# Will this change to a Trainium2 kernel pass its check?

The kernel runs 4 model parts in a row (deberta, vae, musicgen, opt350) on the 8 cores of one Trainium2 chip. It is written with Tile and Bass and kept as a source tree under src/, which a build step joins into one file. The check builds it, runs it in the instruction-level simulator with the race detector on, and compares the outputs with a reference. The source before the change passes.

## The change

~~~diff
--- a/src/deberta/ffn.py
+++ b/src/deberta/ffn.py
@@ -75,7 +75,7 @@
             ready.append(residual(k, s, m, bank, "b_down", d.x1, d))
         s.pe.last(*d.w_down, *d.hid)
         squared = square(k, s, d.work, d.sq, PARTS, centre(k, s, d.z, d.zb, d.work, 6, ready, PARTS))
-        dve.after(*deviation(k, s, d.sq, d.stat[:], 7, PARTS, squared, lambda: keep_warm(k, 5, 11)))
+        dve.after(*deviation(k, s, d.sq, d.stat[:], 7, PARTS, squared, lambda: keep_warm(k, 5, 20)))
         c, y = own(d.work[:]), own(d.y0T[:])
         spread = own(d.stat[:].unsqueeze(1)).to_broadcast([128, 2, *c.shape[2:]])
         rooted = [dve.up(nc.vector.tensor_tensor(c[:, b:b + 2], c[:, b:b + 2], spread, ALU.mult)) for b in (0, 2)]
--- a/src/musicgen/attention.py
+++ b/src/musicgen/attention.py
@@ -73,7 +73,7 @@
         s.act.last(m.hT, m.small, k.mp.cols, k.consts.eps, k.arena.psum, m.kT, m.s, m.p, m.soft)
 def to_memory(k, m):
     with k.sections.open("m_cross") as s:
-        keep_warm(k, 7, 12)
+        keep_warm(k, 7, 4)
         ready = normed(k, s, m, "c", project_out(k, s, m.got[0], m.w["o"], 12))
         kept = list(project(k, s, m, ready, ((4, "cq", m.qT, False),)))
         attend(k, s, m, m.ckT, m.cv, m.mix[1], False, kept)
--- a/src/schedule.py
+++ b/src/schedule.py
@@ -21,7 +21,7 @@
 from src.opt350 import layer as opt350
 from src.opt350.config import VECTORS as OPT_VECTORS
 from src.opt350.plan import Plan as OptPlan
-from src.vae import conv, edges
+from src.vae import conv, edges, fuse
 from src.vae import layer as vae
 from src.vae import output as vae_output
 from src.vae.config import VECTORS as VAE_VECTORS
@@ -52,19 +52,25 @@
         for p in (k.vp, k.mp, k.op):
             p.turn(7)
         turn_back.finish(k, d)
+        fuse.first(k, e)
+        turn_back.turn(k, d)
         k.stream.hold(e.norms[0].got[:])
         musicgen.load(k, m, "o")
     def second():
         k.stream.hold(e.norms[1].got[:])
-        opt350.load(k, o, "k_past", "v_past")
+        opt350.load(k, o, "k_past")
     def third():
         k.stream.hold(e.got_x[:])
-        musicgen.load(k, m, "co", "up", "down")
+        musicgen.load(k, m, "co")
+        opt350.load(k, o, "v_past")
+        musicgen.load(k, m, "up")
     return first, second, third
 def beside_musicgen(k, d, m, o, only):
     def first():
+        memory.keys_and_values(k, m)
         opt_attention.turn_keys(k, o, 0)
         k.stream.hold(m.got[0][:])
+        musicgen.load(k, m, "down")
         opt350.load(k, o, "up")
     def second():
         opt_attention.turn_keys(k, o, 1)
@@ -98,8 +104,6 @@
         vae.run(k, e, d.y0T, beside_vae(k, d, e, m, o))
         opt_attention.clear(k, o)
         only = dict(cond=nc.sync.partition_id() == 0)
-        turn_back.turn(k, d)
-        memory.keys_and_values(k, m)
         opt_attention.turn_keys(k, o, 2)
         k.stream.hold(e.rows[:])
         opt350.load(k, o, "q", "k", "v", "o")
--- a/src/vae/layer.py
+++ b/src/vae/layer.py
@@ -16,7 +16,6 @@
         x.gather_each(4, lambda r: got[0][:, r, :], v.norms[0].pay[:])
         tables.load(k, tables.SILU)
         beside[0]()
-        fuse.first(k, v)
         conv.prepare(k, v)
         conv.first(k, v, y0T)
         x.gather(0, got[1][:], v.norms[1].pay[:])
~~~

## Review

The change moves fuse.first, turn_back.turn and memory.keys_and_values and reorders weight loads in src/schedule.py. What do lines 1 to 80 of src/schedule.py look like before the change?

~~~text
$ cat -n src/schedule.py | sed -n '1,80p'
1	from contextlib import ExitStack
2	from src.common import tables
3	from src.common.arena import Arena
4	from src.common.consts import Consts
5	from src.common.map import PARAMS
6	from src.common.params import Params
7	from src.common.section import Sections
8	from src.common.stream import Stream
9	from src.common.warm import keep_warm
10	from src.deberta import layer as deberta
11	from src.deberta import load as deberta_load
12	from src.deberta import turn_back
13	from src.deberta.config import VECTORS as DEBERTA_VECTORS
14	from src.deberta.plan import Plan as DebertaPlan
15	from src.musicgen import memory
16	from src.musicgen import layer as musicgen
17	from src.musicgen import output as musicgen_output
18	from src.musicgen.config import VECTORS as MUSICGEN_VECTORS
19	from src.musicgen.plan import Plan as MusicgenPlan
20	from src.opt350 import attention as opt_attention
21	from src.opt350 import layer as opt350
22	from src.opt350.config import VECTORS as OPT_VECTORS
23	from src.opt350.plan import Plan as OptPlan
24	from src.vae import conv, edges
25	from src.vae import layer as vae
26	from src.vae import output as vae_output
27	from src.vae.config import VECTORS as VAE_VECTORS
28	from src.vae.plan import Plan as VaePlan
29	class Kernel:
30	    def __init__(self, tc, ins, outs, stack):
31	        self.tc, self.nc, self.ins, self.outs = tc, tc.nc, ins, outs
32	        self.arena = Arena(tc, stack)
33	        self.consts = Consts(self.nc, self.arena, 0)
34	        self.sections = Sections(tc, self.nc, self.arena.psum)
35	        self.stream = Stream(tc, self.nc.sync, "stream", 12)
36	        self.start = Stream(tc, self.nc.scalar, "start", 5)
37	        self.side = Stream(tc, self.nc.gpsimd, "side", 4)
38	    def read_index(self):
39	        self.rank_g = self.nc.gpsimd.partition_id()
40	        self.parity_g = self.rank_g % 2
41	def params(k, stream, layer, prefix, names, slot):
42	    vectors = [(n, k.ins[prefix + n] if n != "time" else k.ins[prefix + n][0, :]) for n in names]
43	    return Params(k, layer, vectors, PARAMS + 512 * slot, stream)
44	def small_loads(k):
45	    k.consts.load_rest(k.stream)
46	    k.vp = params(k, k.stream, "v", "vae_", VAE_VECTORS, 1)
47	    k.mp = params(k, k.stream, "m", "musicgen_", MUSICGEN_VECTORS, 2)
48	    k.op = params(k, k.stream, "o", "opt350_", OPT_VECTORS, 3)
49	def beside_vae(k, d, e, m, o):
50	    def first():
51	        k.consts.cast()
52	        for p in (k.vp, k.mp, k.op):
53	            p.turn(7)
54	        turn_back.finish(k, d)
55	        k.stream.hold(e.norms[0].got[:])
56	        musicgen.load(k, m, "o")
57	    def second():
58	        k.stream.hold(e.norms[1].got[:])
59	        opt350.load(k, o, "k_past", "v_past")
60	    def third():
61	        k.stream.hold(e.got_x[:])
62	        musicgen.load(k, m, "co", "up", "down")
63	    return first, second, third
64	def beside_musicgen(k, d, m, o, only):
65	    def first():
66	        opt_attention.turn_keys(k, o, 0)
67	        k.stream.hold(m.got[0][:])
68	        opt350.load(k, o, "up")
69	    def second():
70	        opt_attention.turn_keys(k, o, 1)
71	        k.stream.hold(m.got[1][:])
72	        deberta.store_output(k, d, only)
73	    def third():
74	        k.stream.hold(m.got_tail[:])
75	        opt350.load(k, o, "down")
76	    return first, second, third
77	def last_stores(k, m, e, only):
78	    vae_output.store_output(k, e, only)
79	    musicgen_output.store(k, m)
80	def run(tc, ins, outs):
~~~

Lines 49 to 76 show the hooks before the change. What does run do before and after the VAE layer?

~~~text
$ cat -n src/schedule.py | sed -n '80,135p'
80	def run(tc, ins, outs):
81	    with ExitStack() as stack:
82	        stack.enter_context(tc.manual_schedule())
83	        k = Kernel(tc, ins, outs, stack)
84	        nc = k.nc
85	        d, e, m, o = DebertaPlan(k.arena), VaePlan(k.arena), MusicgenPlan(k.arena), OptPlan(k.arena)
86	        k.read_index()
87	        k.consts.load_eye(k.start)
88	        deberta_load.first(k, d)
89	        keep_warm(k, 4, 7, k.consts.ones)
90	        tables.load(k, tables.LN_EXP)
91	        k.dp = params(k, k.side, "d", "deberta_", DEBERTA_VECTORS, 0)
92	        deberta.project_and_mix(k, d, lambda: small_loads(k))
93	        vae.load(k, e, "c1", "c2", *"kvqo")
94	        k.dp.turn(7)
95	        edges.load(k, e)
96	        heads = lambda: musicgen.load(k, m, "mem", "ck", "cv", "q", "k", "v", "cq")
97	        deberta.feed_forward(k, d, heads, conv.tokens, e.norms[0].pay)
98	        vae.run(k, e, d.y0T, beside_vae(k, d, e, m, o))
99	        opt_attention.clear(k, o)
100	        only = dict(cond=nc.sync.partition_id() == 0)
101	        turn_back.turn(k, d)
102	        memory.keys_and_values(k, m)
103	        opt_attention.turn_keys(k, o, 2)
104	        k.stream.hold(e.rows[:])
105	        opt350.load(k, o, "q", "k", "v", "o")
106	        homes = [deberta.home(d), vae_output.home(e)]
107	        musicgen.run(k, m, e.rows, o.xT, homes, beside_musicgen(k, d, m, o, only))
108	        ride = m.y2[:], m.y2_mine[:], "R p c -> S (R p) c"
109	        opt350.run(k, o, lambda: musicgen_output.fold_rows(k, m), ride, lambda: last_stores(k, m, e, only))
~~~

memory.keys_and_values moves into the first MusicGen hook. Where does src/musicgen/layer.py call its first hook, relative to the attention that reads the cross keys?

~~~text
$ cat -n src/musicgen/layer.py | sed -n '1,60p'
1	from src.common.exchange import Exchange
2	from src.musicgen import attention, mlp, output
3	def load(k, m, *names):
4	    for n in names:
5	        if n == "mem":
6	            k.stream.load(m.mem, (m.mem[:], k.ins["musicgen_mem"][:, :]))
7	        else:
8	            k.stream.rows(m.w[n], k.ins["musicgen_w_" + n][:, :])
9	def run(k, m, source, xT, homes, beside):
10	    with Exchange(k, [m.got[0][:], m.got[1][:], m.got_tail[:], m.got_rows[:], *(h[0] for h in homes)], 4 + len(homes)) as x:
11	        attention.to_itself(k, m, source)
12	        x.gather(0, m.got[0][:], m.mix[0][:], hold=True)
13	        x.collect(4, homes[:1])
14	        beside[0]()
15	        attention.to_memory(k, m)
16	        x.gather(1, m.got[1][:], m.mix[1][:], hold=True)
17	        x.collect(5, homes[1:])
18	        beside[1]()
19	        mlp.expand(k, m)
20	        x.gather(2, m.got_tail[:], m.tail[:].rearrange("p a t -> p (a t)"), hold=True)
21	        beside[2]()
22	        mlp.contract(k, m)
23	        x.scatter(3, m.got_rows[:], m.part[:], "R (S p) c -> S (R p) c", p=16)
24	    output.take_tail(k, m, xT)
~~~

What does memory.keys_and_values read, write and release in src/musicgen/memory.py?

~~~text
$ cat -n src/musicgen/memory.py | sed -n '1,60p'
1	from src.common.gemm import accumulate
2	from src.musicgen.config import MB, T
3	def keys_and_values(k, m):
4	    nc = k.nc
5	    with k.sections.open("m_memory") as s:
6	        ps = k.arena.bank_bf(1)[:, 0:MB * T].rearrange("p (a t) -> p a t", t=T)
7	        for a in range(MB):
8	            mm = nc.tensor.transpose(ps[:, a, :], m.mem[:, 128 * a:128 * a + 128], k.consts.eye[:])
9	        s.dve.after(s.pe, s.pe.up(mm))
10	        s.pe.after(s.dve, s.dve.up(nc.vector.tensor_copy(m.memT[:], ps)))
11	        out = k.arena.bank(2)
12	        accumulate(nc, out[:, 0:T], [(m.w["ck"][:, a, :], m.memT[:, a, :]) for a in range(MB)])
13	        s.dve.after(s.pe, s.pe.up(accumulate(nc, out[:, 128:256], [(m.memT[:, a, :], m.w["cv"][:, a, :]) for a in range(MB)])))
14	        s.dve.up(nc.vector.tensor_copy(m.ckT[:], out[:, 0:T]))
15	        s.dve.up(nc.vector.tensor_copy(m.cv[:], out[:, 128:256]))
16	        s.pe.last(m.mem, m.memT, m.w["ck"], m.w["cv"], k.consts.eye, k.arena.psum)
17	        s.dve.last(m.memT, m.ckT, m.cv, k.arena.psum)
~~~

The change puts turn_back.turn after fuse.first and before conv.prepare. What do finish and turn do in src/deberta/turn_back.py, and which tiles do they touch?

~~~text
$ cat -n src/deberta/turn_back.py | sed -n '1,60p'
1	from concourse import mybir
2	from src.deberta.config import HALF, KB
3	from src.deberta.steps import scale_block
4	ALU = mybir.AluOpType
5	def finish(k, d):
6	    nc, first = k.nc, lambda t: t.rearrange("p b (h t) -> p b h t", h=2)[:, :, :, 0:16]
7	    with k.sections.open("d_finish") as s:
8	        c, stat = first(d.work[:, 0:4, :]), first(d.stat[:].unsqueeze(1))
9	        s.dve.up(nc.vector.tensor_tensor(c, c, stat.to_broadcast([128, 4, 2, 16]), ALU.mult))
10	        rest = d.work[:, 4:KB, :]
11	        s.dve.up(nc.vector.tensor_tensor(rest, rest, d.stat[:].unsqueeze(1).to_broadcast(list(rest.shape)), ALU.mult))
12	        s.dve.after(s.dve)
13	        for b in range(KB):
14	            out, value = (first(d.y0T[:])[:, b], c[:, b]) if b < 4 else (d.y0T_rest[:, b - 4, :], d.work[:, b, :])
15	            scale_block(k, s.dve, s.act, out, value, k.dp.col("g_m", b), k.dp.col("b_m", b))
16	        s.dve.last(d.work, d.stat, d.y0T, d.y0T_rest, k.dp.cols)
17	def turn(k, d):
18	    nc, source = k.nc, lambda m: d.y0T[:, m, :] if m < 4 else d.y0T_rest[:, m - 4, :]
19	    with k.sections.open("d_turn_back") as s:
20	        for p in range(2):
21	            ps = k.arena.bank_bf(p)[0:HALF, 0:KB * 128]
22	            for m in range(KB):
23	                mm = nc.tensor.transpose(ps[:, 128 * m:128 * m + 128], source(m)[:, HALF * p:HALF * p + HALF], k.consts.eye[:])
24	            s.act.after(s.pe, s.pe.up(mm))
25	            s.act.up(nc.scalar.copy(d.y0[:, p, :], ps))
26	        s.pe.last(d.y0T, d.y0T_rest, k.arena.psum, k.consts.eye)
27	        s.act.last(d.y0, k.arena.psum)
~~~

How does src/common/arena.py place tiles and banks?

~~~text
$ cat -n src/common/arena.py | sed -n '1,34p'
1	from bisect import bisect
2	from concourse import mybir
3	BF, F32 = mybir.dt.bfloat16, mybir.dt.float32
4	SIZE = 212_800
5	BANK = 512
6	PARTS = (0, 3, 6)
7	class Psum:
8	    def __init__(self):
9	        self.touched = []
10	class Arena:
11	    def __init__(self, tc, stack):
12	        self.nc = tc.nc
13	        self.base = -(-self.nc.sbuf_base // 64) * 64
14	        slack = self.base - self.nc.sbuf_base
15	        stack.enter_context(self.nc.sbuf_tensor("arena", [128, SIZE + slack], mybir.dt.uint8))
16	        ends = (*PARTS[1:], 8)
17	        self.parts = [stack.enter_context(self.nc.psum_tensor(f"psum{a}", [128, (b - a) * BANK], F32)) for a, b in zip(PARTS, ends)]
18	        self.psum = Psum()
19	    def place(self, name, shape, dtype, offset):
20	        width = mybir.dt.size(dtype) if hasattr(mybir.dt, "size") else {BF: 2, F32: 4}[dtype]
21	        for n in shape[1:]:
22	            width *= n
23	        assert offset % 32 == 0 and 0 <= offset and offset + width <= SIZE, (name, offset, width)
24	        return self.nc.alloc_sbuf_tensor_at(name, shape, dtype, offset=self.base + offset)
25	    def part(self, i):
26	        return self.parts[bisect(PARTS, i) - 1]
27	    def bank(self, i, n=1):
28	        assert self.part(i) is self.part(i + n - 1), (i, n)
29	        at = i - PARTS[bisect(PARTS, i) - 1]
30	        if self.part(i) not in self.psum.touched:
31	            self.psum.touched.append(self.part(i))
32	        return self.part(i)[:, at * BANK:(at + n) * BANK]
33	    def bank_bf(self, i, n=1):
34	        return self.bank(i, n).bitcast(BF)
~~~

What do after, up and last do in src/common/section.py?

~~~text
$ cat -n src/common/section.py | sed -n '1,44p'
1	from src.common.arena import Psum
2	ENGINES = ("tensor", "scalar", "vector", "gpsimd", "sync")
3	class Steps:
4	    def __init__(self, engine, sem, done):
5	        self.engine, self.sem, self.done, self.n = engine, sem, done, 0
6	    def up(self, inst, by=1):
7	        inst.then_inc(self.sem, by)
8	        self.n += by
9	        return self.n
10	    def after(self, other, n=None):
11	        if n != 0:
12	            self.engine.wait_ge(other.sem, other.n if n is None else n)
13	    def last(self, *tensors):
14	        assert self.n, "nothing counted yet"
15	        whole = lambda t: t if isinstance(t, Psum) or hasattr(t, "space") and hasattr(t, "ap") and not hasattr(t, "alloc_name") else t[:]
16	        self.done.setdefault((self.sem, self.n), []).extend(map(whole, tensors))
17	class Sections:
18	    def __init__(self, tc, nc, psum, sets=2):
19	        self.tc, self.nc, self.psum, self.turn = tc, nc, psum, 0
20	        self.sets = [{e: tc.alloc_semaphore(f"step_{e}_{i}") for e in ENGINES[:4]} for i in range(sets)]
21	        self.dma = {}
22	    def open(self, name, dma=()):
23	        sems = self.sets[self.turn % len(self.sets)]
24	        self.turn += 1
25	        for d in dma:
26	            if d not in self.dma:
27	                self.dma[d] = self.tc.alloc_semaphore(f"dma_{d}")
28	        return Section(self, name, sems, {d: self.dma[d] for d in dma})
29	class Section:
30	    def __init__(self, owner, name, sems, dma):
31	        self.done, self.psum = {}, owner.psum
32	        self.guard = owner.tc.tile_critical(name=name, done=self.done)
33	        nc = owner.nc
34	        self.pe, self.act, self.dve, self.pool = (Steps(getattr(nc, e), sems[e], self.done) for e in ENGINES[:4])
35	        self.dma = {d: Steps(nc.sync, sem, self.done) for d, sem in dma.items()}
36	    def __enter__(self):
37	        self.guard.__enter__()
38	        self.psum.touched.clear()
39	        return self
40	    def __exit__(self, *error):
41	        parts = [t[:] for t in self.psum.touched]
42	        for listed in self.done.values():
43	            listed[:] = [x for t in listed for x in (parts if isinstance(t, Psum) else [t])]
44	        return self.guard.__exit__(*error)
~~~

Where do the DeBERTa tiles y0T, y0T_rest, y0 and work lie in src/deberta/plan.py?

~~~text
$ cat -n src/deberta/plan.py | sed -n '1,59p'
1	from src.common.arena import BF, F32
2	from src.common.map import DEBERTA_DOWN, DEBERTA_TOKENS, DEBERTA_UP, VAE_WORK
3	from src.deberta.config import HALF, HB, KB, MINE, QUERIES, TOKENS, WINDOW
4	class Plan:
5	    def __init__(self, arena):
6	        at = arena.place
7	        self.w_up = [at(f"d_w_up{i}", [128, KB, 768], BF, DEBERTA_UP + 9_216 * i) for i in range(4)]
8	        self.w_down = [at(f"d_w_down{i}", [128, 6, KB * 128], BF, DEBERTA_DOWN + 9_216 * i) for i in range(4)]
9	        o = DEBERTA_TOKENS
10	        self.xT = at("d_xT", [128, KB, QUERIES], BF, o)
11	        self.k_own = [at(f"d_k_own{i}", [128, 128 * n], BF, o + 7_680 + 1_024 * i) for i, n in enumerate((4, 1))]
12	        self.k2_own = [at("d_k2_own0", [128, 256], BF, o + 8_960), at("d_k2_own1", [64, 128], BF, o + 9_472)]
13	        self.v_own = at("d_v_own", [128, 5, 192], BF, o + 9_728)
14	        self.x_own = at("d_x_own", [HALF, 2, KB * 128], BF, o + 11_648)
15	        self.x = [at(f"d_x{i}", [128, KB * 128], BF, o + 15_360 + 1_536 * i) for i in range(5)]
16	        self.s = [at(f"d_s{i}", [128, TOKENS], F32, o + 15_360 + 5_120 * i) for i in range(2)]
17	        self.p = [at(f"d_p{i}", [128, TOKENS], BF, o + 25_600 + 2_560 * i) for i in range(2)]
18	        o += 30_720
19	        self.w_qkv = [at(f"d_w_{n}", [128, KB, 192], BF, o + 2_304 * i) for i, n in enumerate("qkv")]
20	        o += 6_912
21	        self.kT = [at(f"d_kT{i}", [128, TOKENS], BF, o + 2_560 * i) for i in range(2)]
22	        o += 5_120
23	        self.qT = [at(f"d_qT{i}", [128, QUERIES], BF, o + 1_280 * i) for i in range(2)]
24	        self.v = at("d_v", [128, TOKENS // 128, 192], BF, o + 2_560)
25	        self.mix = at("d_mix", [128, 5, 192], BF, o + 6_400)
26	        o += 8_320
27	        self.win = [at(f"d_win{h}", [128, WINDOW], BF, o + 4_608 * h) for h in range(3)]
28	        o += 13_824
29	        self.pT = [at(f"d_pT{i}", [128, 10, 128], BF, o + 2_560 * i) for i in range(2)]
30	        o += 7_680
31	        self.mixA = at("d_mixA", [128, 8, HALF], BF, o)
32	        self.mixB = at("d_mixB", [128, 8, HALF], BF, o + 1_280)
33	        self.gotA = at("d_gotA", [128, 8, HALF], BF, o + 2_560)
34	        self.gotB = at("d_gotB", [128, 8, HALF], BF, o + 3_840)
35	        o += 5_120
36	        self.small = at("d_small", [128, 15, 4], F32, o)
37	        self.b_rows = at("d_b_rows", [3, 192], BF, o + 256)
38	        self.b = at("d_b", [128, 6], F32, o + 640)
39	        o += 672
40	        self.w_oA = at("d_w_oA", [128, 4, KB * 128], BF, o)
41	        self.w_oB = at("d_w_oB", [128, 2, KB * 128], BF, o + 6_144)
42	        o += 9_216
43	        self.xoT = at("d_xoT", [128, KB, MINE], BF, o)
44	        self.end = o + 1_920
45	        o = DEBERTA_TOKENS
46	        self.z = at("d_z", [128, KB, MINE], F32, o)
47	        self.work = at("d_work", [128, KB, MINE], F32, o + 3_840)
48	        self.x1 = at("d_x1", [128, KB, MINE], F32, o + 7_680)
49	        self.x1b = at("d_x1b", [128, KB, MINE + 1], BF, o + 12_160)
50	        self.bias = at("d_bias", [128, HB], F32, o + 14_112)
51	        o += 15_360
52	        self.sq = at("d_sq", [128, KB, MINE], BF, o + 10_240)
53	        self.zb = at("d_zb", [128, KB, MINE], BF, o + 12_160)
54	        self.hid = [at(f"d_hid{g}", [128, 3, MINE], BF, o + 960 * g) for g in range(HB // 3)]
55	        self.stat = at("d_stat", [128, MINE], F32, DEBERTA_TOKENS + 11_520)
56	        self.y0T = at("d_y0T", [128, 4, MINE], BF, o + 8_320)
57	        self.y0T_rest = at("d_y0T_rest", [128, KB - 4, MINE], BF, o + 9_600)
58	        self.y0 = at("d_y0", [HALF, 2, KB * 128], BF, o)
59	        self.home = at("d_home", [HALF, 8, 2, KB * 128], BF, VAE_WORK)
~~~

Where do the VAE tiles lie in src/vae/plan.py?

~~~text
$ cat -n src/vae/plan.py | sed -n '1,51p'
1	from src.common.arena import BF, F32
2	from src.common.map import DEBERTA_TOKENS, EDGES, HOME_1, VAE_WEIGHTS, VAE_WORK
3	from src.vae.config import DIM, KB, MINE, PAY, RUN
4	class Norm:
5	    def __init__(self, at, n, o):
6	        self.pay = at(f"v_pay{n}", [128, PAY], F32, o)
7	        self.got = at(f"v_got{n}", [128, 8, PAY], F32, o + 128)
8	        self.mean = at(f"v_mean{n}", [128, 2, KB], F32, o + 928)
9	        self.t = at(f"v_t{n}", [128, 3, KB], F32, o + 960)
10	        self.a = at(f"v_a{n}", [128, KB], F32, o + 1_024)
11	        self.b = at(f"v_b{n}", [128, KB], F32, o + 1_056)
12	class Plan:
13	    def __init__(self, arena):
14	        at, o = arena.place, VAE_WEIGHTS
15	        self.w_c = [at(f"v_w_c{i}", [128, 3, KB, DIM], BF, o + 12_288 * i) for i in range(2)]
16	        o += 24_576
17	        self.w = {n: at(f"v_w_{n}", [128, KB, DIM], BF, o + 4_096 * i) for i, n in enumerate("qkvo")}
18	        t = DEBERTA_TOKENS
19	        self.wT = {n: at(f"v_w_{n}T", [128, KB, DIM], BF, t + 4_096 * i) for i, n in enumerate("qkv")}
20	        self.w_qk = at("v_w_qk", [128, KB, DIM], BF, t + 18_432)
21	        self.w_vo = at("v_w_vo", [128, KB, DIM], BF, t + 25_600)
22	        self.k_bias = at("v_k_bias", [128, KB], F32, t + 29_696)
23	        self.o_bias = at("v_o_bias", [128, KB], F32, t + 29_728)
24	        self.b16 = at("v_b16", [128, 2 * KB], BF, t + 29_760)
25	        o = VAE_WORK
26	        self.got_x = at("v_got_x", [128, 8, KB, MINE], BF, o)
27	        self.xr = at("v_xr", [128, 8, DIM], BF, o + 8_192)
28	        o += 16_384
29	        self.norms = [Norm(at, n, o + 1_088 * n) for n in range(3)]
30	        o += 3_264
31	        self.h = at("v_h", [128, KB, 2, RUN + 2], BF, o)
32	        self.y = at("v_y", [128, KB, MINE], F32, o + 1_056)
33	        self.x1 = at("v_x1", [128, KB, MINE], F32, o + 3_104)
34	        o += 5_152
35	        self.edge = at("v_edge", [128, 4, 32], F32, EDGES)
36	        self.picked = at("v_picked", [128, KB, 4, 32], F32, o)
37	        self.ends = at("v_ends", [128, KB, 4], F32, o + 2_048)
38	        self.valid = at("v_valid", [128, 4], F32, o + 2_112)
39	        self.b_time = at("v_b_time", [128, KB], F32, o + 2_144)
40	        self.top = at("v_top", [128, 4], F32, o + 2_176)
41	        self.h3 = at("v_h3", [128, KB, MINE], BF, o + 1_024)
42	        o += 2_208
43	        self.x1b = at("v_x1b", [128, KB, MINE], BF, o)
44	        self.qk = at("v_qk", [128, KB, MINE], BF, o + 1_024)
45	        self.junk = at("v_junk", [128, 2, KB, MINE], BF, o + 2_048)
46	        self.p = at("v_p", [128, 8 * MINE], BF, o + 2_048)
47	        self.pT = at("v_pT", [128, 8, MINE], BF, o + 4_096)
48	        self.x1c = at("v_x1c", [128, KB, MINE], F32, o + 6_144)
49	        self.y1 = at("v_y1", [128, DIM], BF, o + 2_048)
50	        self.rows = at("v_rows", [128, DIM], BF, o + 8_192)
51	        self.home = at("v_home", [MINE, 8, DIM], BF, HOME_1)
~~~

The plans put y0 at DEBERTA_TOKENS+15360, apart from wT and w_qk. Does src/musicgen/attention.py keep banks 1 or 2 live between its sections?

~~~text
$ cat -n src/musicgen/attention.py | sed -n '1,80p'
1	from concourse import mybir
2	from src.common import rows
3	from src.common.softmax import soften
4	from src.common.warm import keep_warm
5	from src.musicgen.config import KB, SCALE, T
6	ALU, ACT = mybir.AluOpType, mybir.ActivationFunctionType
7	def project(k, s, m, ready, jobs):
8	    nc = k.nc
9	    for a in range(KB):
10	        s.pe.after(*ready[a])
11	        for bank, w, out, rowwise in jobs:
12	            lhsT, rhs = (m.hT[:, a, :], m.w[w][:, a, :]) if rowwise else (m.w[w][:, a, :], m.hT[:, a, :])
13	            mm = nc.tensor.matmul(k.arena.bank(bank)[:, 0:T], lhsT, rhs, start=a == 0, stop=a == KB - 1)
14	            if a == KB - 1:
15	                s.pe.up(mm)
16	    for i, (bank, w, out, rowwise) in enumerate(jobs):
17	        e = s.dve if i % 2 == 0 else s.act
18	        e.after(s.pe, s.pe.n - len(jobs) + 1 + i)
19	        copy = nc.vector.tensor_copy if i % 2 == 0 else nc.scalar.copy
20	        yield e, e.up(copy(out[:], k.arena.bank(bank)[:, 0:T]))
21	def attend(k, s, m, kT, v, mix, masked, kept):
22	    nc, bank = k.nc, k.arena.bank
23	    pe, dve = s.pe, s.dve
24	    heads = [slice(64 * h, 64 * h + 64) for h in range(2)]
25	    for step in kept[:2]:
26	        pe.after(*step)
27	    scores = [bank(2 + h)[:, 0:T] for h in range(2)]
28	    at = [pe.up(nc.tensor.matmul(scores[h], m.qT[rows_, :], kT[rows_, :], start=True, stop=True)) for h, rows_ in enumerate(heads)]
29	    keep_warm(k, 7, 9)
30	    finished = soften(k, s, scores, m.p, m.soft, SCALE, at, (k.consts.causal32, m.s) if masked else None)
31	    ps = k.arena.bank_bf(6)[:, 0:2 * T].rearrange("p (h t) -> p h t", h=2)
32	    for step in kept[2:]:
33	        pe.after(*step)
34	    for h in range(2):
35	        pe.after(dve, finished[h])
36	        mm = nc.tensor.transpose(ps[:, h, :], m.p[:, h, :], k.consts.eye[:])
37	    dve.after(pe, pe.up(mm))
38	    pe.after(dve, dve.up(nc.vector.tensor_copy(m.pT[:], ps)))
39	    for h, rows_ in enumerate(heads):
40	        mm = nc.tensor.matmul(bank(7)[rows_, 0:T], v[:, rows_], m.pT[:, h, :], start=True, stop=True)
41	    dve.after(pe, pe.up(mm))
42	    dve.up(nc.vector.tensor_copy(mix[:], bank(7)[:, 0:T]))
43	def project_out(k, s, got, w, warm):
44	    steps = []
45	    for n in range(2):
46	        for r in range(8):
47	            mm = k.nc.tensor.matmul(k.arena.bank(n), got[:, r, :], w[:, r, 512 * n:512 * n + 512], start=False, stop=r == 7, skip_group_check=True)
48	        steps.append((s.pe, s.pe.up(mm)))
49	    keep_warm(k, 7, warm)
50	    return steps
51	def normed(k, s, m, which, ready, then=None, between=None):
52	    banks = [k.arena.bank(n) for n in range(2)]
53	    parts = [(x, m.xn[:, 512 * n:512 * n + 512]) for n, x in enumerate(banks)]
54	    return turned(k, s, m, which, rows.normalize(k, s, list(zip(banks, ready)), parts, m.small, then, between))
55	def turned(k, s, m, which, parts, same=False):
56	    return rows.turn(k, s, m.xn, m.hT, k.mp.span("g_" + which, KB), k.mp.span("b_" + which, KB), parts, (2, 3), same)
57	def finish(k, s, m, pe, dve, act):
58	    s.pe.last(m.xn, m.hT, k.consts.eye, k.arena.psum, *pe)
59	    s.dve.last(m.xn, m.hT, m.small, k.mp.cols, k.arena.psum, *dve)
60	    s.act.last(m.xn, m.hT, m.small, k.mp.cols, k.consts.eps, k.arena.psum, *act)
61	def to_itself(k, m, source):
62	    nc = k.nc
63	    with k.sections.open("m_self") as s:
64	        for n in range(2):
65	            nc.tensor.matmul(k.arena.bank(n), k.consts.eye[:], source[:], start=True, stop=True)
66	        keep_warm(k, 7, 6)
67	        parts = rows.normalize(k, s, [(source[:], None)], [(source[:], m.xn[:, 0:512])], m.small)
68	        ready = turned(k, s, m, "a", parts, same=True)
69	        kept = list(project(k, s, m, ready, ((4, "q", m.qT, False), (5, "k", m.kT, False), (6, "v", m.v, True))))
70	        attend(k, s, m, m.kT, m.v, m.mix[0], True, kept)
71	        s.pe.last(source, m.xn, m.hT, k.consts.eye, k.arena.psum, m.w["q"], m.w["k"], m.w["v"], m.qT, m.kT, m.v, m.p, m.pT)
72	        s.dve.last(source, m.xn, m.hT, m.small, k.mp.cols, k.arena.psum, m.qT, m.v, m.s, m.p, m.pT, m.soft, m.mix[0], k.consts.all32)
73	        s.act.last(m.hT, m.small, k.mp.cols, k.consts.eps, k.arena.psum, m.kT, m.s, m.p, m.soft)
74	def to_memory(k, m):
75	    with k.sections.open("m_cross") as s:
76	        keep_warm(k, 7, 12)
77	        ready = normed(k, s, m, "c", project_out(k, s, m.got[0], m.w["o"], 12))
78	        kept = list(project(k, s, m, ready, ((4, "cq", m.qT, False),)))
79	        attend(k, s, m, m.ckT, m.cv, m.mix[1], False, kept)
80	        finish(k, s, m, (m.w["o"], m.w["cq"], m.got[0], m.qT, m.ckT, m.cv, m.p, m.pT),
~~~

Line 65 of src/musicgen/attention.py puts the source into banks 0 and 1, and line 47 adds to them with start=False in m_cross. keys_and_values uses bank 1 between them. The transpose span in bank 1 is MB times T elements. What are MB, T and MEM in src/musicgen/config.py?

~~~text
$ cat -n src/musicgen/config.py | sed -n '1,9p'
1	T, DIM, MEM = 128, 1024, 768
2	KB, MB = DIM // 128, MEM // 128
3	HID = 512
4	HB = HID // 128
5	SCALE = 0.125
6	TAIL = 24
7	VECTORS = ("g_a", "b_a", "g_c", "b_c", "g_m", "b_m")
8	CORES = ("core_a", "core_b", "hbm")
9	SPEC = {f"musicgen_w_{n}": (None, CORES) for n in ("q", "k", "v", "cq", "ck", "cv", "up")} | {"musicgen_w_down": (CORES, None)}
~~~

Does any other line of src/ preload banks 0 and 1 with start=True or start=False between m_self and m_cross?

~~~text
$ grep -rnE 'start=False|start=True|skip_group_check' src
src/opt350/attention.py:51:    mm = nc.tensor.matmul(scores[:, PAST:PAST + 1], o.qk[:].rearrange("p b h -> p (b h)"), o.ones[:], start=True, stop=True)
src/opt350/attention.py:70:    dve.after(pe, pe.up(nc.tensor.matmul(new, k.consts.spread32[0:2 * B, :], o.new[:], start=True, stop=True)))
src/deberta/attention.py:30:            mm = self.nc.tensor.matmul(self.scores(u)[:, c0:c1], q, kT[p0:p0 + 64, c0:c1], start=True, stop=True)
src/deberta/ffn.py:15:        return nc.tensor.matmul(hidden(m // SET)[:, m % SET, :], w, d.x1b[:, a, :], start=start, stop=stop, skip_group_check=True)
src/deberta/out.py:17:            mm = nc.tensor.matmul(k.arena.bank(m)[:, 0:MINE], d.w_oB[:, j, 128 * m:128 * m + 128], slots[:, j, 160:320], start=False, stop=j == 1)
src/musicgen/output.py:10:            mm = nc.tensor.matmul(ps, k.consts.eye[:], m.got_tail[:, r, :], start=False, stop=r == 7, skip_group_check=True)
src/musicgen/output.py:21:            s.act.after(s.pe, s.pe.up(nc.tensor.matmul(ps, k.consts.fold, m.got_rows[:, cols], start=True, stop=True)))
src/musicgen/mlp.py:20:                mm = nc.tensor.matmul(out, m.x[:, 128 * a:128 * a + 128], k.consts.eye32[:, T - TAIL:T], start=a == 0, stop=False, skip_group_check=True)
src/musicgen/mlp.py:38:                mm = nc.tensor.matmul(hidden[:, b, :], w, m.hT[:, a, :], start=a + b == 0, stop=a == KB - 1, skip_group_check=True)
src/musicgen/attention.py:28:    at = [pe.up(nc.tensor.matmul(scores[h], m.qT[rows_, :], kT[rows_, :], start=True, stop=True)) for h, rows_ in enumerate(heads)]
src/musicgen/attention.py:40:        mm = nc.tensor.matmul(bank(7)[rows_, 0:T], v[:, rows_], m.pT[:, h, :], start=True, stop=True)
src/musicgen/attention.py:47:            mm = k.nc.tensor.matmul(k.arena.bank(n), got[:, r, :], w[:, r, 512 * n:512 * n + 512], start=False, stop=r == 7, skip_group_check=True)
src/musicgen/attention.py:65:            nc.tensor.matmul(k.arena.bank(n), k.consts.eye[:], source[:], start=True, stop=True)
src/vae/fuse.py:70:            mm = nc.tensor.matmul(out, v.x1c[:, m, :], k.consts.eye32[:], start=m % 2 == 0, stop=False, skip_group_check=True)
src/vae/steps.py:9:    return k.nc.tensor.matmul(place(k, banks, m), lhsT, rhs, start=first and m % 2 == 0, stop=last, skip_group_check=True)
src/vae/attention.py:73:                mm = nc.tensor.matmul(bank(2 + half)[:, 0:256], v.h3[:, a, :], v.w_vo[:, a, 256 * half:256 * half + 256], start=False, stop=a == KB - 1, skip_group_check=True)
src/vae/groupnorm.py:9:    dve.after(pe, pe.up(nc.tensor.matmul(ps, k.consts.block1632, g.got[:, :, 0:STATS], start=True, stop=True)))
src/common/warm.py:7:        mm = k.nc.tensor.matmul(out, eye, eye.unsqueeze(1).to_broadcast([128, 3, 128]), start=True, stop=True)
~~~

The config gives MB=6 and T=128, and the start-flag list shows no second preload of the residual before m_cross.

## Verdict

1. The change moves fuse.first and turn_back.turn, reorders loads, alters warm-up counts and moves memory.keys_and_values into the first MusicGen hook.
2. src/musicgen/layer.py lines 11 to 15 place that hook between m_self and m_cross. Before the change, memory.keys_and_values ran ahead of m_self.
3. src/musicgen/attention.py line 65 puts the residual source into banks 0 and 1; line 47 adds the projection there with start=False. src/musicgen/memory.py lines 6 to 8 now transpose mem into bank 1: MB times T is 6 times 128, 768 bf16 elements, 1536 of 2048 bytes. Declared last uses order these accesses but do not restore the residual.
4. turn writes y0 at DEBERTA_TOKENS+15360 to 18432; wT ends at 12288 and w_qk starts at 18432. It stays clear; finish still precedes fuse.first.
5. Item 3 weighs most. The second half of the MusicGen residual is likely wrong without a stop. Still open is whether the simulator flags this.

Forecast: wrong values.

## The check

~~~text
tile_stack_deberta_vae_musicgen_opt350.py: 49 modules, 2196 lines
Relative error of output 0 in the simulator: 2.824e-03
Relative error of output 1 in the simulator: 3.828e-03
Relative error of output 2 in the simulator: 5.068e-01
Relative error of output 3 in the simulator: 7.187e-01
E   AssertionError: relative error 5.068494e-01 > 2e-2 in output 2
E   assert 0.5068494297136983 < 0.02
1 failed
~~~

## Finding the cause

The check shows wrong values: outputs 2 and 3 have relative errors 0.507 and 0.719, outputs 0 and 1 stay within 0.004, and no bad read was named. Does moving the transposes and products of m_memory from banks 1 and 2 to banks 4 and 5 preserve the residual and restore both outputs?

The message names output 2, relative error 0.507, and the check lists output 3 at 0.719. src/musicgen/attention.py line 65 writes the residual source to banks 0 and 1 in m_self, and line 47 adds the output projection to them with start=False in m_cross. The change calls memory.keys_and_values from the first hook of beside_musicgen, which src/musicgen/layer.py line 14 runs between those sections. src/musicgen/memory.py lines 6 to 8 then transpose mem into bank 1 and overwrite 1536 of its 2048 bytes, 768 bf16 elements. m_cross no longer finds the residual in those bytes. The error likely reaches output 3 through o.xT, which musicgen.run receives. Bank 2 of line 11 holds no part of the residual, but banks 4 and 5 together keep the section off the PSUM tensor that carries it.

~~~diff
--- a/src/musicgen/memory.py
+++ b/src/musicgen/memory.py
@@ -3,12 +3,12 @@
 def keys_and_values(k, m):
     nc = k.nc
     with k.sections.open("m_memory") as s:
-        ps = k.arena.bank_bf(1)[:, 0:MB * T].rearrange("p (a t) -> p a t", t=T)
+        ps = k.arena.bank_bf(4)[:, 0:MB * T].rearrange("p (a t) -> p a t", t=T)
         for a in range(MB):
             mm = nc.tensor.transpose(ps[:, a, :], m.mem[:, 128 * a:128 * a + 128], k.consts.eye[:])
         s.dve.after(s.pe, s.pe.up(mm))
         s.pe.after(s.dve, s.dve.up(nc.vector.tensor_copy(m.memT[:], ps)))
-        out = k.arena.bank(2)
+        out = k.arena.bank(5)
         accumulate(nc, out[:, 0:T], [(m.w["ck"][:, a, :], m.memT[:, a, :]) for a in range(MB)])
         s.dve.after(s.pe, s.pe.up(accumulate(nc, out[:, 128:256], [(m.memT[:, a, :], m.w["cv"][:, a, :]) for a in range(MB)])))
         s.dve.up(nc.vector.tensor_copy(m.ckT[:], out[:, 0:T]))
~~~

The kernel likely builds and passes: banks 0 and 1 keep the residual from m_self to m_cross, and outputs 2 and 3 likely fall below the 2e-2 bound, while outputs 0 and 1 stay near 2.8e-3 and 3.8e-3.

~~~text
tile_stack_deberta_vae_musicgen_opt350.py: 49 modules, 2196 lines
Relative error of output 0 in the simulator: 2.824e-03
Relative error of output 1 in the simulator: 3.828e-03
Relative error of output 2 in the simulator: 4.706e-03
Relative error of output 3 in the simulator: 8.278e-03
1 passed
~~~

The fix was run again with one part left out at a time (lines of the changed kernel):
- src/musicgen/memory.py:6: needed; without it: E   AssertionError: relative error 5.068494e-01 > 2e-2 in output 2
- src/musicgen/memory.py:11: not needed, the check passes without it.

What is left of the fix, which passes:

~~~diff
--- a/src/musicgen/memory.py
+++ b/src/musicgen/memory.py
@@ -3,7 +3,7 @@
 def keys_and_values(k, m):
     nc = k.nc
     with k.sections.open("m_memory") as s:
-        ps = k.arena.bank_bf(1)[:, 0:MB * T].rearrange("p (a t) -> p a t", t=T)
+        ps = k.arena.bank_bf(4)[:, 0:MB * T].rearrange("p (a t) -> p a t", t=T)
         for a in range(MB):
             mm = nc.tensor.transpose(ps[:, a, :], m.mem[:, 128 * a:128 * a + 128], k.consts.eye[:])
         s.dve.after(s.pe, s.pe.up(mm))
~~~

## Why

In src/musicgen/attention.py, to_itself puts the residual source into PSUM banks 0 and 1, and project_out, in to_memory, relies on finding it there: its matmuls have start=False. The change calls memory.keys_and_values from the first MusicGen hook, between those sections, and its transposes of m.mem write over 1536 of bank 1's 2048 bytes, so the residual is lost there. The check failed with 0.507 in output 2. With the transposes in bank 4 and the products still in bank 2 it passes; with only the products moved, output 2 fails again at 0.507. The runs do not isolate what project_out makes of the overwritten bank.

In these runs, output 2 was wrong when m_memory transposed into bank 1 between m_self and m_cross, and held when m_memory ran before m_self or transposed into bank 4.

Read before the verdict: src/schedule.py:1-80, src/schedule.py:80-135, src/musicgen/layer.py:1-60, src/musicgen/memory.py:1-60, src/deberta/turn_back.py:1-60, src/common/arena.py:1-34, src/common/section.py:1-44, src/deberta/plan.py:1-59, src/vae/plan.py:1-51, src/musicgen/attention.py:1-80, src/musicgen/config.py:1-9.
